# Will this change to a Trainium2 kernel pass its check?

The kernel runs 3 model parts in a row (pythia1b, helium, granmoe) on the 8 cores of one Trainium2 chip. It is written with Tile and Bass and kept as a source tree under src/, which a build step joins into one file. The check builds it, runs it in the instruction-level simulator with the race detector on, and compares the outputs with a reference. The source before the change passes.

## The change

~~~diff
--- a/src/granmoe/body.py
+++ b/src/granmoe/body.py
@@ -32,6 +32,6 @@
     finish.residual(k, 6)
 def late_rows(k):
     p_finish.open_late(k, (5, 0))
-    warm_wide(k, 6, 7, k.a["w_down"][:, 0, :512])
+    warm_wide(k, 6, 3, k.a["w_down"][:, 0, :512])
     k.pieces_late = p_finish.rows_late(k, (5, 0))
 
--- a/src/granmoe/plan.py
+++ b/src/granmoe/plan.py
@@ -4,7 +4,7 @@
 SMALL = 8192
 BUFFERS = [
     ("k_past", "act", 36864, (ROWS, SEQS, LANES * HEAD), BF16, "front", "down_b"),
-    ("v_stage0", "act", 16896, (ROWS, 8, LANES * HEAD), BF16, "singles", "hdown"),
+    ("v_stage0", "w1", 56832, (ROWS, 8, LANES * HEAD), BF16, "singles", "hdown"),
     ("v_stage1", "act", 9216, (ROWS, 6, LANES * HEAD), BF16, "singles", "hdown"),
     ("v_stage2", "act", 45056, (ROWS, 8, LANES * HEAD), BF16, "singles", "hdown"),
     ("v_stage3", "act", 67712, (ROWS, 2, LANES * HEAD), BF16, "singles", "hdown"),
--- a/src/helium/body.py
+++ b/src/helium/body.py
@@ -19,7 +19,6 @@
     k.act.preload_act_table_set("natural_log_exp_and_others")
     opened = finish.residual(k, "early", EARLY_BANK)
     filled = gate_up.together(k, (0, 1, 2))
-    k.folded_early = finish.fold_early(k, EARLY_BANK, opened)
     norm.root(k, ROOT_BANK)
     k.act.preload_act_table_set("silu_and_others")
     gate_up.scale(k, 0, filled)
@@ -27,12 +26,14 @@
     for f in range(4):
         gate_up.join(k, f)
         gate_up.scale(k, f + 2, filled if f == 0 else gate_up.single(k, f + 2))
-    early_rows(k)
+        if f == 2:
+            k.folded_early = finish.fold_early(k, EARLY_BANK, opened)
     gate_up.join(k, 4)
     gate_up.join(k, 5)
     gate_up.scale(k, 6, gate_up.single(k, 6))
+    k.gate_up_done = k.now("pe")
+    early_rows(k)
     gate_up.join(k, 6)
-    k.gate_up_done = k.now("pe")
 def early_rows(k):
     (k.piece_early,) = to_rows(k, k.a["own_early"], [(slice(0, EARLY), k.a["piece_early"])], EARLY_BANK, ("act",), k.folded_early)
 def down_first(k):
--- a/src/pythia1b/plan.py
+++ b/src/pythia1b/plan.py
@@ -28,8 +28,8 @@
     ("recv_b1", "act", 30720, (P, 8, HALF), BF16, "front", "down_a"),
     ("recv_y0", "act", 6144, (P, 8, HALF), BF16, "down_b", "gate_up"),
     ("recv_y1", "act", 9216, (P, 8, HALF), BF16, "down_b", "gate_up"),
-    ("send_early", "w1", 56832, (P, TILES, EARLY), BF16, "down_b", "hdown"),
-    ("recv_early", "act", 16896, (P, 8, 2 * EARLY), BF16, "down_b", "gate_up"),
+    ("send_early", "w1", 56832, (P, TILES, EARLY), BF16, "down_b", "gate_up"),
+    ("recv_early", "act", 16896, (P, 8, 2 * EARLY), BF16, "down_b", "singles"),
     ("send_late", "w1", 26624, (P, TILES, LATE), BF16, "hdown", "decode"),
     ("recv_late", "w1", 42496, (P, 8, 2 * LATE), BF16, "hdown", "decode"),
     ("own_b", "const", 4096, (P, 2, HALF), BF16, "down_b", "decode"),
--- a/src/schedule.py
+++ b/src/schedule.py
@@ -43,11 +43,14 @@
     section.finish("hid_b", k.keys_read)
     section.finish("h_hid h_root", k.joined[6])
     section.finish("w_o w_down recv_x", k.now("pe"))
-    section.finish("h_down", k.now("pe"), *k.stream.marks("h_down"))
+    section.finish("h_down", k.now("pe"))
     for bank in k.banks[:4]:
         section.finish(f"bank{bank.number}", *bank.free)
     section.finish("x w_v w_q w_k h_a h_m w_up", k.up_done)
     section.finish("w_gate h_up_lo h_up_hi h_in0 h_in1 recv_b0 recv_b1", k.gate_up_done)
+    section.finish("rows_8 rows_1 row_trig trig_raw rope_tab rope_tmp junk q_t k_t v_r probs probs_t", k.gate_up_done)
+    section.finish("g_wq g_wk g_wv f_tmp send_b h_sq", k.gate_up_done)
+    section.finish("recv_early own_early fold_tmp", k.piece_early)
     section.finish("k_past", k.keys_read)
     section.finish("hid_a", k.hid_ready[0, 7])
     section.finish("mix_t", k.mixed)
@@ -104,7 +107,7 @@
     h_body.inputs(k)
     exchange.signal(k, "read", k.kept, *k.squared, k.h_in_ready[1, 7])
     h_body.gate_and_up(k)
-    k.stream.feed(g_load.values(k), k.folded_early, k.h_in_ready[1, 7], *k.squared, k.kept, k.keys_read, sent(k, "rows_b"))
+    k.stream.feed(g_load.values(k), k.h_in_ready[1, 7], *k.squared, k.kept, k.keys_read, sent(k, "rows_b"))
     prepare.sort_values(k)
     exchange.signal(k, "gated", k.gate_up_done)
     prepare.clear_parts(k)
~~~

## Review

The change moves early folding and row work in helium, moves v_stage0 into the w1 region, shortens send_early's phases, lengthens recv_early's by one phase, and edits feeds and finish marks. What do the lines of src/schedule.py show about section finishes and the order of phases?

~~~text
$ cat -n src/schedule.py | sed -n '1,80p'
1	from src.common import consts, exchange, store, vectors
2	from src.common.exchange import arrival, row_transfer, sent
3	from src.common.kit import take
4	from src.common.shapes import OWN
5	from src.granmoe import body as g_body
6	from src.granmoe import finish as g_finish
7	from src.granmoe import load as g_load
8	from src.granmoe import prepare
9	from src.granmoe import project
10	from src.helium import body as h_body
11	from src.helium import load as h_load
12	from src.pythia1b import load, norm, prompt, second
13	def run(k):
14	    with k.open("constants", ends=("pool",)):
15	        consts.emit(k)
16	        norm.constants(k)
17	        prepare.constants(k)
18	    with k.open("first") as section:
19	        layer_one(k)
20	        layer_two(k)
21	        finish_first(k, section)
22	        store.rows_landed(k, section, "rows_b")
23	    store.prompt_b(k)
24	    with k.open("second") as section:
25	        forget_first(k)
26	        end_of_layer_two(k)
27	        layer_three(k)
28	        store.rows_landed(k, section, "rows_early")
29	        section.finish("rows_h0", k.pieces_h[0])
30	        section.finish("rows_h1", k.pieces_h[1])
31	        section.finish("g_part recv_z", k.part_z)
32	        section.finish("g_rows", k.residual_kept)
33	        section.finish("rows_late", *k.pieces_late)
34	    store.prompt_early(k)
35	    stored(k, "rows_h0", store.helium_0)
36	    stored(k, "rows_h1", store.helium_1)
37	    stored(k, "rows_late", store.prompt_late)
38	    with k.open("final"):
39	        g_finish.fold(k, 1)
40	        exchange.all_sent(k)
41	    store.decoded(k)
42	def finish_first(k, section):
43	    section.finish("hid_b", k.keys_read)
44	    section.finish("h_hid h_root", k.joined[6])
45	    section.finish("w_o w_down recv_x", k.now("pe"))
46	    section.finish("h_down", k.now("pe"), *k.stream.marks("h_down"))
47	    for bank in k.banks[:4]:
48	        section.finish(f"bank{bank.number}", *bank.free)
49	    section.finish("x w_v w_q w_k h_a h_m w_up", k.up_done)
50	    section.finish("w_gate h_up_lo h_up_hi h_in0 h_in1 recv_b0 recv_b1", k.gate_up_done)
51	    section.finish("k_past", k.keys_read)
52	    section.finish("hid_a", k.hid_ready[0, 7])
53	    section.finish("mix_t", k.mixed)
54	    section.finish("own_b", k.folded_b)
55	    section.finish("f_q f_k f_v", k.weights_folded)
56	    section.finish("keys_t", k.keys_repeated)
57	    section.finish("recv_y0 recv_y1", k.h_in_ready[1, 7])
58	    section.finish("y_last", k.kept)
59	    section.finish("v_past v_stage0 v_stage1 v_stage2 v_stage3", k.values_made)
60	    section.finish("recv_z", k.parts_cleared)
61	    section.finish("g_x g_mix", k.cleared)
62	    section.finish("x_own", k.small["rest"].now())
63	    section.finish("rows_2", k.small["biases"].now())
64	    section.finish_loads("g_wo")
65	    section.finish("send_h", k.now("act"))
66	def forget_first(k):
67	    k.hid_ready, k.joined = {key: None for key in k.hid_ready}, [None] * 7
68	    k.mixed = k.folded_early = k.keys_repeated = k.cleared = k.kept = None
69	def stored(k, rows, out):
70	    with k.open(rows) as section:
71	        store.rows_landed(k, section, rows)
72	    out(k)
73	def layer_one(k):
74	    for sp_half, act_half in zip(load.prompt(k, 0), load.prompt(k, 1)):
75	        k.stream.load(k.sp, *sp_half)
76	        k.stream.load(k.act, *act_half)
77	    vectors.load_gains(k)
78	    vectors.load_small(k)
79	    k.stream.feed(load.projections(k) + load.up(k) + load.out(k))
80	    vectors.load_own(k)
~~~

Lines 18 to 65 call layer_one and layer_two in one section called first (end_of_layer_two stands in second), with finish marks at lines 43 to 65 that name tiles and the events releasing them. In what order do layers two and three run, and where are the values fed and the early exchange signalled?

~~~text
$ cat -n src/schedule.py | sed -n '80,159p'
80	    vectors.load_own(k)
81	    k.stream.feed(g_load.projections(k) + g_load.keys(k))
82	    prompt.projections(k, prompt.front(k))
83	    k.stream.feed(h_load.gate(k) + h_load.up_low(k), k.k_filled)
84	    prompt.attention_and_up(k)
85	    k.hold(k.pool, k.softmax_done)
86	    project.clear(k)
87	    second.up_first_half(k)
88	    k.stream.feed(h_load.up_high(k), k.up_done)
89	    second.down_second_half(k)
90	    second.turn_keys(k)
91	    k.folded_b = [second.gather_half_b(k, lane) for lane in range(2)][-1]
92	    prepare.repeat_keys(k)
93	    second.down_early(k, range(0, 16, 2))
94	    second.send_early(k)
95	    second.turn_half_b(k, second.RESIDUAL_BANK)
96	    halves = [row_transfer(k.a["piece_b"][:, n, :], k.a["rows_b"][:, n]) for n in range(2)]
97	    exchange.to_root(k, [exchange.Job("rows_b", halves, (*k.pieces_b, arrival(k, "y1")))])
98	    k.stream.feed(h_load.down(k) + g_load.output(k), arrival(k, "y1"), sent(k, "y1"), sent(k, "part_early"))
99	    project.keep_residual(k)
100	    prepare.load_library(k)
101	    h_body.squares(k, 0)
102	    h_body.squares(k, 1)
103	def layer_two(k):
104	    h_body.inputs(k)
105	    exchange.signal(k, "read", k.kept, *k.squared, k.h_in_ready[1, 7])
106	    h_body.gate_and_up(k)
107	    k.stream.feed(g_load.values(k), k.folded_early, k.h_in_ready[1, 7], *k.squared, k.kept, k.keys_read, sent(k, "rows_b"))
108	    prepare.sort_values(k)
109	    exchange.signal(k, "gated", k.gate_up_done)
110	    prepare.clear_parts(k)
111	    h_body.down_first(k)
112	    exchange.gather(k, "x", k.a["send_x"], k.a["recv_x"], k.shared, arrival(k, "read"))
113	    early = exchange.Job("rows_early", [row_transfer(k.a["piece_early"], k.a["rows_early"])], (k.piece_early, arrival(k, "gated")))
114	    exchange.to_root(k, [early])
115	def end_of_layer_two(k):
116	    take(h_body.down_lane(k, 0))
117	    h_body.send_lane(k, 0)
118	def layer_three(k):
119	    lane_1 = h_body.down_lane(k, 1)
120	    take(lane_1, 2)
121	    g_body.decode(k, lane_1)
122	    second.send_late(k, k.late_parts, arrival(k, "gated"))
123	    g_body.late_rows(k)
124	    z = exchange.Job("z", [(lambda rank: k.a["recv_z"][:, rank, :], k.a["g_part"])], (k.part_z,), from_root=False)
125	    rows = [from_first_columns(k, f"rows_h{n}", k.pieces_h[n]) for n in range(2)]
126	    exchange.to_root(k, [*rows, z, from_first_columns(k, "rows_late", *k.pieces_late)])
127	def from_first_columns(k, rows, *ready):
128	    return exchange.Job(rows, [row_transfer(k.a[rows][:, :OWN], k.a[rows])], ready, from_root=False)
~~~

Lines 107 to 113 show the values fed after gate_and_up and the signal gated sent on gate_up_done; the layer order is given by the calls at lines 19 to 27. Which buffers, with what region, offset, size and phases, lie beside v_stage0 in the granmoe plan?

~~~text
$ cat -n src/granmoe/plan.py | sed -n '1,70p'
1	from src.common.arena import BF16, F32
2	from src.common.shapes import P
3	from src.granmoe.config import COLUMNS, HEAD, LANES, NEW, PADDED, PAIRS, ROWS, SEQS, TILES
4	SMALL = 8192
5	BUFFERS = [
6	    ("k_past", "act", 36864, (ROWS, SEQS, LANES * HEAD), BF16, "front", "down_b"),
7	    ("v_stage0", "act", 16896, (ROWS, 8, LANES * HEAD), BF16, "singles", "hdown"),
8	    ("v_stage1", "act", 9216, (ROWS, 6, LANES * HEAD), BF16, "singles", "hdown"),
9	    ("v_stage2", "act", 45056, (ROWS, 8, LANES * HEAD), BF16, "singles", "hdown"),
10	    ("v_stage3", "act", 67712, (ROWS, 2, LANES * HEAD), BF16, "singles", "hdown"),
11	    ("v_past", "w1", 44544, (ROWS, LANES, SEQS * HEAD), BF16, "hdown", "decode"),
12	    ("g_wq", "act", 49152, (P, TILES, 2 * HEAD), BF16, "front", "up"),
13	    ("g_wk", "act", 51200, (P, TILES, HEAD), BF16, "front", "up"),
14	    ("g_wv", "act", 52224, (P, TILES, HEAD), BF16, "front", "up"),
15	    ("f_tmp", "act", 53248, (P, 2, TILES * HEAD), F32, "front", "up"),
16	    ("g_wo", "w2", 28672, (P, 2, 1024), BF16, "down_b", "final"),
17	    ("keys_t", "act", 49152, (P, PAIRS, COLUMNS), BF16, "down_b", "decode"),
18	    ("f_q", "act", 57984, (P, TILES, 2, 2 * HEAD), BF16, "front", "decode"),
19	    ("f_k", "act", 62080, (P, TILES, 2 * HEAD), BF16, "front", "decode"),
20	    ("f_v", "act", 64128, (P, TILES, 2 * HEAD), BF16, "front", "decode"),
21	    ("recv_z", "w1", 38400, (P, 8, 256), BF16, "hdown", "final"),
22	    ("g_trig", "const", 3264, (P, 2, 32), BF16, "front", "final"),
23	    ("row_trig", "const", 1472, (1, 2, 32), BF16, "front", "front"),
24	    ("parity", "const", 2816, (P, PAIRS, 2, 2), F32, "front", "final"),
25	    ("pick_new", "const", 3008, (NEW + 1, P), BF16, "front", "final"),
26	    ("g_x", "const", 3392, (P, TILES, PADDED), BF16, "up", "decode"),
27	    ("g_sq", "w1", SMALL + 512, (P, TILES, SEQS), BF16, "hdown", "decode"),
28	    ("g_root", "w1", SMALL + 896, (P, SEQS), F32, "hdown", "decode"),
29	    ("g_mask", "w1", SMALL + 992, (P, PAIRS, 2, 2), F32, "hdown", "decode"),
30	    ("g_q", "w1", SMALL + 1184, (P, PAIRS, 2, 2), BF16, "hdown", "decode"),
31	    ("g_ktmp", "w1", SMALL + 1280, (P, PAIRS, 2), F32, "hdown", "decode"),
32	    ("g_v", "w1", SMALL + 1376, (P, SEQS), F32, "hdown", "decode"),
33	    ("g_top", "w1", SMALL + 1472, (P, 2, 48), F32, "hdown", "decode"),
34	    ("g_diff", "w1", SMALL + 1856, (P, LANES, 48), F32, "hdown", "decode"),
35	    ("g_p", "w1", SMALL + 2624, (P, LANES, 48), BF16, "hdown", "decode"),
36	    ("g_tmp", "w1", SMALL + 3008, (P, 3, 48), F32, "hdown", "decode"),
37	    ("g_mix", "const", 3904, (P, 16, 2, 2), BF16, "up", "decode"),
38	    ("g_part", "w1", SMALL + 3584, (P, 256), BF16, "hdown", "final"),
39	    ("g_rows", "w1", SMALL + 4096, (P, 256), F32, "hdown", "final"),
40	    ("g_out", "w1", SMALL + 5120, (P, 256), BF16, "hdown", "final"),
41	]
~~~

Which buffers in src are placed in w1 or act, with which offsets, shapes and first and last phases, so that overlaps with v_stage0 at w1 56832 can be worked out, and where is the order of the phases defined?

~~~text
$ grep -rnE '"(w1|act)", [0-9]+|PHASES|^(P|TILES|EARLY|LATE|HALF|ROWS|SEQS|LANES|HEAD|OWN)\b.*=' src
src/common/arena.py:6:PHASES = ("front", "qk", "attend", "up", "down_b", "down_a", "gate_up", "singles", "hdown", "decode", "final")
src/common/arena.py:15:        self.span = range(PHASES.index(first), PHASES.index(last) + 1)
src/common/shapes.py:1:P = 128
src/common/shapes.py:5:HALF = 192
src/common/shapes.py:6:EARLY, LATE = 128, 64
src/common/shapes.py:7:TILES = 16
src/common/shapes.py:8:OWN = 256
src/pythia1b/config.py:2:HEAD = 256
src/pythia1b/config.py:7:ROWS = 3
src/pythia1b/config.py:8:LANES = 8
src/pythia1b/plan.py:4:    ("x", "w1", 0, (P, 3, 2048), BF16, "front", "front"),
src/pythia1b/plan.py:5:    ("w_v", "w1", 12288, (P, 2, 2048), BF16, "front", "qk"),
src/pythia1b/plan.py:6:    ("w_q", "w1", 20480, (P, 2, 2048), BF16, "front", "qk"),
src/pythia1b/plan.py:7:    ("w_k", "w1", 28672, (P, 2, 2048), BF16, "front", "qk"),
src/pythia1b/plan.py:8:    ("h_a", "w1", 36864, (P, TILES, T), BF16, "front", "qk"),
src/pythia1b/plan.py:9:    ("h_m", "w1", 49280, (P, TILES, T), BF16, "front", "up"),
src/pythia1b/plan.py:13:    ("hid_b", "act", 0, (P, 8, HALF), BF16, "attend", "down_b"),
src/pythia1b/plan.py:14:    ("hid_a", "act", 3072, (P, 8, HALF), BF16, "up", "decode"),
src/pythia1b/plan.py:15:    ("q_t", "act", 6144, (P, 2, T), BF16, "qk", "attend"),
src/pythia1b/plan.py:16:    ("k_t", "act", 7680, (P, 2, T), BF16, "qk", "attend"),
src/pythia1b/plan.py:17:    ("trig_raw", "act", 9216, (32, 2, T // 32, 32), BF16, "front", "qk"),
src/pythia1b/plan.py:18:    ("junk", "act", 12288, (P, 2048), BF16, "front", "front"),
src/pythia1b/plan.py:19:    ("v_r", "act", 13824, (P, 3, OWN), BF16, "qk", "attend"),
src/pythia1b/plan.py:20:    ("probs", "act", 11520, (P, 3, T), BF16, "attend", "attend"),
src/pythia1b/plan.py:21:    ("probs_t", "act", 9216, (P, 3, T), BF16, "attend", "attend"),
src/pythia1b/plan.py:22:    ("mix_t", "act", 15360, (P, 2, T), BF16, "attend", "decode"),
src/pythia1b/plan.py:23:    ("rope_tab", "act", 16896, (64, 2, T), BF16, "front", "attend"),
src/pythia1b/plan.py:24:    ("rope_tmp", "act", 18432, (64, 2, T), F32, "attend", "attend"),
src/pythia1b/plan.py:25:    ("x_own", "act", 66176, (P, 3, OWN), BF16, "front", "decode"),
src/pythia1b/plan.py:26:    ("send_b", "act", 21504, (P, TILES, HALF), BF16, "down_b", "down_a"),
src/pythia1b/plan.py:27:    ("recv_b0", "act", 27648, (P, 8, HALF), BF16, "front", "down_a"),
src/pythia1b/plan.py:28:    ("recv_b1", "act", 30720, (P, 8, HALF), BF16, "front", "down_a"),
src/pythia1b/plan.py:29:    ("recv_y0", "act", 6144, (P, 8, HALF), BF16, "down_b", "gate_up"),
src/pythia1b/plan.py:30:    ("recv_y1", "act", 9216, (P, 8, HALF), BF16, "down_b", "gate_up"),
src/pythia1b/plan.py:31:    ("send_early", "w1", 56832, (P, TILES, EARLY), BF16, "down_b", "hdown"),
src/pythia1b/plan.py:32:    ("recv_early", "act", 16896, (P, 8, 2 * EARLY), BF16, "down_b", "gate_up"),
src/pythia1b/plan.py:33:    ("send_late", "w1", 26624, (P, TILES, LATE), BF16, "hdown", "decode"),
src/pythia1b/plan.py:34:    ("recv_late", "w1", 42496, (P, 8, 2 * LATE), BF16, "hdown", "decode"),
src/pythia1b/plan.py:37:    ("fold_tmp", "act", 12288, (P, 2, 2 * EARLY), F32, "down_b", "decode"),
src/pythia1b/plan.py:38:    ("piece_b", "act", 67712, (96, 2, OWN), BF16, "down_a", "gate_up"),
(83 lines in all)
~~~

The grep gave the phase order front to final, send_early at w1 56832, and recv_early at act 16896, but only 40 of 83 lines. How does src/common/arena.py place tiles, detect overlaps of offset and phase, and order a reuse of bytes within one section?

~~~text
$ cat -n src/common/arena.py | sed -n '1,80p'
1	import math
2	from contextlib import contextmanager
3	from concourse import mybir
4	BF16, F32 = mybir.dt.bfloat16, mybir.dt.float32
5	WIDTH = {BF16: 2, F32: 4}
6	PHASES = ("front", "qk", "attend", "up", "down_b", "down_a", "gate_up", "singles", "hdown", "decode", "final")
7	ZONES = {"const": (0, 6656), "w1": (6656, 61568), "w2": (68224, 32768), "w3": (100992, 40960), "act": (141952, 70400)}
8	TOTAL = 212736
9	BANKS = 8
10	class Buffer:
11	    def __init__(self, name, zone, offset, shape, dtype, first, last):
12	        self.name, self.shape, self.dtype = name, shape, dtype
13	        self.bytes = math.prod(shape[1:]) * WIDTH[dtype]
14	        self.start = ZONES[zone][0] + offset
15	        self.span = range(PHASES.index(first), PHASES.index(last) + 1)
16	        assert offset % 32 == 0 and offset + self.bytes <= ZONES[zone][1], f"{name}: does not fit its zone"
17	    def clashes(self, other):
18	        bytes_meet = self.start < other.start + other.bytes and other.start < self.start + self.bytes
19	        return bytes_meet and self.span.start < other.span.stop and other.span.start < self.span.stop
20	class Arena:
21	    def __init__(self, nc, base, banks, plans):
22	        self.nc, self.base, self.bank = nc, base, banks
23	        self.buffers = {}
24	        for plan in plans:
25	            for row in plan:
26	                new = Buffer(*row)
27	                assert new.name not in self.buffers, f"{new.name}: placed twice"
28	                for old in self.buffers.values():
29	                    assert not new.clashes(old), f"{new.name} and {old.name} share bytes in one phase"
30	                self.buffers[new.name] = new
31	        self.tensors, self.touched = {}, set()
32	    def __getitem__(self, name):
33	        self.touched.add(name)
34	        return self.whole(name)
35	    def whole(self, name):
36	        if name.startswith("bank"):
37	            return self.bank[int(name[4:])][:, :]
38	        if name not in self.tensors:
39	            b = self.buffers[name]
40	            self.tensors[name] = self.nc.alloc_sbuf_tensor_at(name, list(b.shape), b.dtype, offset=self.base + b.start)
41	        return self.tensors[name][tuple(slice(None) for _ in self.buffers[name].shape)]
42	    def f32(self, bank, parts, *dims):
43	        self.touched.add(f"bank{bank}")
44	        flat = self.bank[bank][:parts, : math.prod(dims)]
45	        return _shaped(flat, dims)
46	    def bf16(self, bank, parts, *dims):
47	        self.touched.add(f"bank{bank}")
48	        n = math.prod(dims)
49	        flat = self.bank[bank][:parts, : (n + 1) // 2].bitcast(BF16)
50	        return _shaped(flat[:, :n], dims)
51	def _shaped(flat, dims):
52	    if len(dims) == 1:
53	        return flat
54	    names = "abcd"[: len(dims)]
55	    pattern = f"p ({' '.join(names)}) -> p {' '.join(names)}"
56	    return flat.rearrange(pattern, **dict(zip(names[1:], dims[1:])))
57	@contextmanager
58	def open_arena(nc, plans):
59	    from contextlib import ExitStack
60	    with ExitStack() as stack:
61	        base = -(-nc.sbuf_base // 32) * 32
62	        stack.enter_context(nc.sbuf_tensor("arena_slab", [128, TOTAL // 4], F32))
63	        banks = [stack.enter_context(nc.psum_tensor(f"bank{b}", [128, 512], F32)) for b in range(BANKS)]
64	        yield Arena(nc, base, banks, plans)
~~~

The grep gave 40 of 83 lines, with no helium line among them. Which buffers does the helium plan place in w1 and act, at which offsets and phases, and which of these meet w1 56832 or act 16896?

~~~text
$ grep -rnE '"(w1|act|w2)", |^[A-Z, ]+ = |_BANK' src/helium
src/helium/down.py:3:FIRST = 168
src/helium/body.py:7:DOWN_BANKS = (0, 1, 2, 3)
src/helium/body.py:8:EARLY_BANK, ROOT_BANK = 1, 7
src/helium/body.py:9:LAST_BANK = 7
src/helium/body.py:20:    opened = finish.residual(k, "early", EARLY_BANK)
src/helium/body.py:22:    k.folded_early = finish.fold_early(k, EARLY_BANK, opened)
src/helium/body.py:23:    norm.root(k, ROOT_BANK)
src/helium/body.py:37:    (k.piece_early,) = to_rows(k, k.a["own_early"], [(slice(0, EARLY), k.a["piece_early"])], EARLY_BANK, ("act",), k.folded_early)
src/helium/body.py:40:        down.product(k, d, DOWN_BANKS[d], range(6))
src/helium/body.py:42:        bank = LAST_BANK if d == 7 else DOWN_BANKS[d % 4]
src/helium/body.py:46:        bank = DOWN_BANKS[n % 4]
src/helium/norm.py:15:    k.squared += (k.done("act", k.act.activation(k.a["h_sq"][:, lane], k.a[f"recv_y{lane}"], ACT.Square)),)
src/helium/config.py:1:HIDDEN = 880
src/helium/config.py:3:WIDTH = 2048
src/helium/plan.py:4:BUFFERS = [
src/helium/plan.py:5:    ("w_gate", "w1", 0, (P, 8, 2 * HIDDEN), BF16, "attend", "singles"),
src/helium/plan.py:6:    ("h_up_lo", "w1", 28160, (P, 6, 2 * HIDDEN), BF16, "attend", "singles"),
src/helium/plan.py:7:    ("h_up_hi", "w1", 49280, (P, 2, 2 * HIDDEN), BF16, "down_b", "singles"),
src/helium/plan.py:8:    ("h_down", "w2", 0, (P, 7, 2048), BF16, "down_b", "hdown"),
src/helium/plan.py:9:    ("h_sq", "act", 21504, (P, 2, 8, HALF), BF16, "gate_up", "gate_up"),
src/helium/plan.py:10:    ("h_in0", "act", 27648, (P, 8, HALF), BF16, "gate_up", "singles"),
src/helium/plan.py:11:    ("h_in1", "act", 30720, (P, 8, HALF), BF16, "gate_up", "singles"),
src/helium/plan.py:12:    ("h_hid", "act", 0, (P, 7, HALF), BF16, "gate_up", "hdown"),
src/helium/plan.py:13:    ("h_root", "act", 14336, (P, HALF), F32, "gate_up", "singles"),
src/helium/plan.py:14:    ("h_tmp0", "act", 33792, (P, 2, HALF), F32, "gate_up", "singles"),
src/helium/plan.py:15:    ("h_tmp1", "act", 35328, (P, 2, HALF), F32, "gate_up", "singles"),
src/helium/plan.py:16:    ("send_h", "act", 21504, (P, TILES, HALF), BF16, "hdown", "decode"),
src/helium/plan.py:18:    ("recv_h0", "act", 27648, (P, 8, HALF), BF16, "hdown", "decode"),
src/helium/plan.py:19:    ("recv_h1", "act", 30720, (P, 8, HALF), BF16, "hdown", "decode"),
src/helium/plan.py:20:    ("recv_x", "act", 6144, (P, 8, 192), BF16, "hdown", "decode"),
src/helium/plan.py:22:    ("own_h", "act", 14336, (P, 2, HALF), BF16, "decode", "decode"),
src/helium/plan.py:23:    ("rows_h0", "w1", 0, (96, 2048), BF16, "hdown", "final"),
src/helium/plan.py:24:    ("rows_h1", "w1", 4096, (96, 2048), BF16, "hdown", "final"),
src/helium/gate_up.py:4:BANKS = (0, 2, 3, 4, 5, 6, 7)
src/helium/gate_up.py:13:ORDER = [(lane, i) for lane in range(2) for i in range(6)] + [(lane, i) for i in (6, 7) for lane in range(2)]
src/helium/gate_up.py:40:    k.gated[f] = k.done("act", k.act.activation(tmp[:, 0, :], tmp[:, 0, :], ACT.Silu))
~~~

In the granmoe plan v_stage0 lies at act 16896 from singles to hdown. Which order do gate_and_up, fold_early and early_rows have in src/helium/body.py, and on which engine and bank do they stand before the down projections?

~~~text
$ cat -n src/helium/body.py | sed -n '1,70p'
1	from src.common import exchange
2	from src.common.exchange import arrival, sent
3	from src.common.fold import to_rows
4	from src.common.shapes import EARLY
5	from src.helium import down, gate_up, norm
6	from src.pythia1b import finish
7	DOWN_BANKS = (0, 1, 2, 3)
8	EARLY_BANK, ROOT_BANK = 1, 7
9	LAST_BANK = 7
10	def squares(k, lane):
11	    norm.squares(k, lane, sent(k, "part_b0"), sent(k, "part_b1"))
12	def inputs(k):
13	    k.h_in_ready = {}
14	    for lane in range(2):
15	        norm.scale_input(k, lane)
16	    norm.add_squares(k)
17	def gate_and_up(k):
18	    k.joined, k.gated = [None] * 7, [None] * 7
19	    k.act.preload_act_table_set("natural_log_exp_and_others")
20	    opened = finish.residual(k, "early", EARLY_BANK)
21	    filled = gate_up.together(k, (0, 1, 2))
22	    k.folded_early = finish.fold_early(k, EARLY_BANK, opened)
23	    norm.root(k, ROOT_BANK)
24	    k.act.preload_act_table_set("silu_and_others")
25	    gate_up.scale(k, 0, filled)
26	    gate_up.scale(k, 1, filled)
27	    for f in range(4):
28	        gate_up.join(k, f)
29	        gate_up.scale(k, f + 2, filled if f == 0 else gate_up.single(k, f + 2))
30	    early_rows(k)
31	    gate_up.join(k, 4)
32	    gate_up.join(k, 5)
33	    gate_up.scale(k, 6, gate_up.single(k, 6))
34	    gate_up.join(k, 6)
35	    k.gate_up_done = k.now("pe")
36	def early_rows(k):
37	    (k.piece_early,) = to_rows(k, k.a["own_early"], [(slice(0, EARLY), k.a["piece_early"])], EARLY_BANK, ("act",), k.folded_early)
38	def down_first(k):
39	    for d in range(3):
40	        down.product(k, d, DOWN_BANKS[d], range(6))
41	    for d in range(8):
42	        bank = LAST_BANK if d == 7 else DOWN_BANKS[d % 4]
43	        down.keep_part(k, d, bank, down.product(k, d, bank, range(6, 7) if d < 3 else range(7)), "act")
44	def down_lane(k, lane):
45	    for n, d in enumerate(range(8 + lane, 16, 2)):
46	        bank = DOWN_BANKS[n % 4]
47	        down.keep_part(k, d, bank, down.product(k, d, bank, range(7)), "dve" if n % 2 else "act")
48	        yield
49	def send_lane(k, lane):
50	    send = exchange.lane_of(k.a["send_h"], lane)
51	    exchange.scatter(k, f"part_h{lane}", send, k.a[f"recv_h{lane}"], k.now("act"), k.now("dve"), arrival(k, "gated"))
~~~

Bodies show early_rows moves past gate_up_done; arena.py lines 17 to 19 show only byte-and-phase clash checks, and v_stage0 would follow send_early at w1 56832. Hazards: a lost wait on folded_early, bank 3 in warm_wide, gated sent before early_rows, weakened finish marks. Which bank does warm_wide write, and who holds bank 3 then?

~~~text
$ cat -n src/granmoe/body.py | sed -n '1,60p'
1	from src.common.fold import to_rows
2	from src.common.kit import take
3	from src.common.shapes import OWN
4	from src.common.warm import warm_wide
5	from src.granmoe import attend, finish, project
6	from src.helium import body as h_body
7	from src.helium import finish as h_finish
8	from src.pythia1b import finish as p_finish
9	from src.pythia1b import second
10	FILL = 2
11	def decode(k, lane_1):
12	    k.act.preload_act_table_set("natural_log_exp_and_others")
13	    late, lane_0 = second.down_late(k, (0, 1, 2, 3)), h_finish.fold_on_dve(k, 0)
14	    squared = project.inputs(k, 6)
15	    take(lane_1)
16	    h_body.send_lane(k, 1)
17	    project.root(k, 4, squared)
18	    projected = project.products(k, 5)
19	    take(late, FILL)
20	    project.keep(k, 5, projected)
21	    scored = attend.scores(k, 4)
22	    powers = attend.powers(k, 4, attend.top(k, 4, scored))
23	    take(late)
24	    k.late_parts = k.now("act")
25	    take(lane_0)
26	    folded = h_finish.fold(k, 1, 0)
27	    attend.sums(k, (6, 5), powers)
28	    halves = [(slice(96 * n, 96 * n + 96), k.a[f"rows_h{n}"][:, :OWN]) for n in range(2)]
29	    k.pieces_h = to_rows(k, k.a["own_h"], halves, 2, ("act", "dve"), folded, k.folded_h)
30	    mixed = attend.mix(k, 1)
31	    k.part_z = attend.output(k, 4, mixed)
32	    finish.residual(k, 6)
33	def late_rows(k):
34	    p_finish.open_late(k, (5, 0))
35	    warm_wide(k, 6, 7, k.a["w_down"][:, 0, :512])
36	    k.pieces_late = p_finish.rows_late(k, (5, 0))
~~~

Line 35 passes 6 and 7 to warm_wide, but those lines did not show which argument is a bank or who holds bank 3. Another hazard is that down_first covers d 0 to 7 while h_down loses its stream marks in finish_first. Where are the h_down loads, marks, feed, finish and warm_wide, and who mentions the moved tiles?

~~~text
$ grep -rnE 'h_down|\.marks|def (marks|feed|finish|finish_loads|warm_wide|part|values|sort_values|rows_late|open_late)\(|v_stage|warm_wide\(|send_early"|send_early\b.*k\.a|part_early|k\.a\["(recv|own)_early"|fold_tmp' src
src/schedule.py:46:    section.finish("h_down", k.now("pe"), *k.stream.marks("h_down"))
src/schedule.py:59:    section.finish("v_past v_stage0 v_stage1 v_stage2 v_stage3", k.values_made)
src/schedule.py:98:    k.stream.feed(h_load.down(k) + g_load.output(k), arrival(k, "y1"), sent(k, "y1"), sent(k, "part_early"))
src/common/warm.py:6:def warm_wide(k, count, bank, moving):
src/common/stream.py:14:    def marks(self, name):
src/common/stream.py:16:    def feed(self, loads, *after):
src/common/order.py:25:    def finish(self, names, *marks):
src/common/order.py:28:    def finish_loads(self, names):
src/common/order.py:30:            self.finished[name] = self.k.stream.marks(name)
src/common/fold.py:9:    tmp = k.a["fold_tmp"][:, :, :width]
src/pythia1b/project.py:6:def values(k, d):
src/pythia1b/plan.py:31:    ("send_early", "w1", 56832, (P, TILES, EARLY), BF16, "down_b", "hdown"),
src/pythia1b/plan.py:37:    ("fold_tmp", "act", 12288, (P, 2, 2 * EARLY), F32, "down_b", "decode"),
src/pythia1b/finish.py:31:    return _add(k, "b", lane, bank, k.a["fold_tmp"][:, 0, :HALF], opened)
src/pythia1b/finish.py:33:    k.hold(k.dve, arrival(k, "part_early"))
src/pythia1b/finish.py:34:    take(sum_parts(k, k.a["recv_early"]))
src/pythia1b/finish.py:35:    return [_add(k, "early", j, bank, k.a["fold_tmp"][:, 0, j * EARLY : (j + 1) * EARLY], opened) for j in range(2)][-1]
src/pythia1b/finish.py:36:def open_late(k, banks):
src/pythia1b/finish.py:42:def rows_late(k, banks):
src/pythia1b/second.py:41:        mlp.down_tiles(k, [d, d + 1], 0, EARLY_TOKENS, (5, 6, 7, 4)[d // 2 % 4], k.a["send_early"][:, d : d + 2, :])
src/pythia1b/second.py:43:    exchange.scatter(k, "part_early", both_lanes(k.a["send_early"]), k.a["recv_early"], k.now("act"), arrival(k, "y1"))
src/granmoe/body.py:35:    warm_wide(k, 6, 7, k.a["w_down"][:, 0, :512])
src/granmoe/plan.py:7:    ("v_stage0", "act", 16896, (ROWS, 8, LANES * HEAD), BF16, "singles", "hdown"),
src/granmoe/plan.py:8:    ("v_stage1", "act", 9216, (ROWS, 6, LANES * HEAD), BF16, "singles", "hdown"),
src/granmoe/plan.py:9:    ("v_stage2", "act", 45056, (ROWS, 8, LANES * HEAD), BF16, "singles", "hdown"),
src/granmoe/plan.py:10:    ("v_stage3", "act", 67712, (ROWS, 2, LANES * HEAD), BF16, "singles", "hdown"),
src/granmoe/prepare.py:44:def sort_values(k):
src/granmoe/prepare.py:47:        k.hold(k.dve, k.loaded[f"v_stage{n}"])
src/granmoe/prepare.py:48:        source = k.a[f"v_stage{n}"].rearrange("p b (l e) -> p l b e", l=LANES)
src/granmoe/attend.py:68:    k.hold(k.pe, mixed, *k.stream.marks("g_wo"))
src/granmoe/load.py:8:def values(k):
src/granmoe/load.py:9:    return [(f"v_stage{n}", k.a[f"v_stage{n}"], _past(k, "v_past")[:, seqs]) for n, seqs in enumerate(STAGES)]
src/helium/down.py:10:        k.hold(k.pe, k.loaded[f"h_down{f}"], k.joined[f])
src/helium/down.py:12:        cols = k.a["h_down"][:rows, f, :].rearrange("p (i q j) -> p i j q", i=8, j=2)[:, i, j, :]
src/helium/body.py:37:    (k.piece_early,) = to_rows(k, k.a["own_early"], [(slice(0, EARLY), k.a["piece_early"])], EARLY_BANK, ("act",), k.folded_early)
src/helium/plan.py:8:    ("h_down", "w2", 0, (P, 7, 2048), BF16, "down_b", "hdown"),
src/helium/finish.py:8:    own = k.dve.tensor_tensor(k.a["own_h"][:, j, :], k.a["fold_tmp"][:, 0, :HALF], k.a["own_b"][:, j, :], ALU.add)
src/helium/load.py:16:        loads.append((f"h_down{f}", k.a["h_down"][:rows, f, :], w[128 * f : 128 * f + rows, :]))
~~~

src/helium/down.py line 10 holds the PE on loaded h_down f, and src/helium/load.py line 16 loads each f, so the PE itself waits for those loads; warm_wide takes count then bank. What does finish do with its marks in src/common/order.py, and what happens to tiles with no finish?

~~~text
$ cat -n src/common/order.py | sed -n '1,75p'
1	from typing import NamedTuple
2	ENGINES = ("pe", "act", "dve", "pool", "sp")
3	class Mark(NamedTuple):
4	    sem: object
5	    value: int
6	    section: str | None
7	class Count:
8	    def __init__(self, k, name, step=1):
9	        self.k, self.sem, self.step, self.value = k, k.tc.alloc_semaphore(name), step, 0
10	    def mark(self, inst):
11	        inst.then_inc(self.sem, self.step)
12	        self.value += self.step
13	        return self.now()
14	    def now(self):
15	        return Mark(self.sem, self.value, self.k.section.name)
16	class Bank:
17	    def __init__(self, number):
18	        self.number, self.free = number, ()
19	class Past(dict):
20	    def __missing__(self, name):
21	        return None
22	class Section:
23	    def __init__(self, k, name, ends):
24	        self.k, self.name, self.ends, self.finished = k, name, ends, {}
25	    def finish(self, names, *marks):
26	        for name in names.split():
27	            self.finished[name] = marks
28	    def finish_loads(self, names):
29	        for name in names.split():
30	            self.finished[name] = self.k.stream.marks(name)
31	    def __enter__(self):
32	        k = self.k
33	        assert k.section is None
34	        k.section, k.seen = self, {}
35	        for count in k.all_counts():
36	            count.value = 0
37	        for bank in k.banks:
38	            bank.free = ()
39	        k.a.touched.clear()
40	        k.loaded = Past()
41	        self.done = {}
42	        k.tc.no_sync_barrier()
43	        self.critical = k.tc.tile_critical(name=self.name, done=self.done)
44	        self.critical.__enter__()
45	        return self
46	    def __exit__(self, kind, value, trace):
47	        k = self.k
48	        if kind is None:
49	            self.list_done()
50	        k.section = None
51	        stop = self.critical.__exit__(kind, value, trace)
52	        if kind is None:
53	            k.tc.no_sync_barrier()
54	        return stop
55	    def list_done(self):
56	        k = self.k
57	        ends = [k.counts[name].now() for name in self.ends if k.counts[name].value]
58	        lists = {(m.sem, m.value): [] for marks in self.finished.values() for m in marks}
59	        free = {f"bank{b.number}": b.free for b in k.banks}
60	        for name in sorted(k.a.touched):
61	            marks = self.finished.get(name) or free.get(name) or ends
62	            for mark in marks:
63	                assert mark.section == self.name, f"{name}: finished at a mark of section {mark.section}"
64	                lists.setdefault((mark.sem, mark.value), []).append(k.a.whole(name))
65	        for c in k.all_counts():
66	            if c.value:
67	                lists.setdefault((c.sem, c.value), [])
68	        self.done.update(lists)
69	def hold(k, engine, marks):
70	    for mark in marks:
71	        if mark is None:
72	            continue
73	        assert mark.section in (None, k.section.name), f"a mark of section {mark.section} is waited for in {k.section.name}"
74	        key = (id(engine), id(mark.sem))
75	        if k.seen.get(key, 0) < mark.value:
~~~

order.py lines 55 to 67 give each touched tile its finish marks, else bank free or ends; named marks replace that default. Bank 3 and the byte reuse by v_stage0 stay open. Do warm_wide and the banks helper hold bank.free before writing, and does stream.feed hold its after marks on every load queue?

~~~text
$ grep -rnE '\.free\b|banks\[|moving|\bafter\b|in loads|self\.(queue|loads|engines?|pending|rings?|fed)|def (take_bank|open_bank|bank|marks|load|feed|sent)\b|hold\((self|k\.pe|k\.sp|queue|engine|k, )' src/common
src/common/warm.py:6:def warm_wide(k, count, bank, moving):
src/common/warm.py:9:        k.pe.matmul(k.a.f32(bank, P, 512), k.a["ident"], moving, start=True, stop=True)
src/common/kit.py:22:    def hold(self, engine, *marks):
src/common/kit.py:23:        hold(self, engine, marks)
src/common/kit.py:32:    def bank(self, number):
src/common/kit.py:33:        self.hold(self.pe, *self.banks[number].free)
src/common/kit.py:34:        self.banks[number].free = ()
src/common/kit.py:36:        self.banks[number].free += marks
src/common/stream.py:7:    def load(self, queue, name, out, in_, *after):
src/common/stream.py:10:        k.hold(queue, *after)
src/common/stream.py:12:            k.hold(queue, slot.now())
src/common/stream.py:14:    def marks(self, name):
src/common/stream.py:16:    def feed(self, loads, *after):
src/common/stream.py:17:        for name, out, in_ in loads:
src/common/stream.py:18:            self.load(self.k.sp, name, out, in_, *after)
src/common/order.py:18:        self.number, self.free = number, ()
src/common/order.py:38:            bank.free = ()
src/common/order.py:59:        free = {f"bank{b.number}": b.free for b in k.banks}
src/common/order.py:69:def hold(k, engine, marks):
src/common/vectors.py:43:    k.hold(k.pe, k.small["gains"].now())
src/common/vectors.py:52:    k.hold(k.pe, k.small["biases"].now())
src/common/fold.py:21:    k.hold(k.pe, *ready)
src/common/fold.py:22:    outs = [k.a.bf16(bank, n, len(pieces), 2, P)[:, m] if one else k.a.bf16(banks[m], n, 2, P) for m in range(len(pieces))]
src/common/exchange.py:11:def _open(k, name, after):
src/common/exchange.py:13:    k.hold(k.pool, *after)
src/common/exchange.py:15:def _send(k, name, out, in_, after, **pattern):
src/common/exchange.py:16:    port = _open(k, name, after)
src/common/exchange.py:22:    after: tuple
src/common/exchange.py:36:            for mark in job.after:
src/common/exchange.py:54:def sent(k, name):
src/common/exchange.py:56:def signal(k, name, *after):
src/common/exchange.py:57:    port = _open(k, name, after)
src/common/exchange.py:60:def scatter(k, name, send, recv, *after):
src/common/exchange.py:61:    _send(k, name, recv, send, after, rearrange="R p S t -> S p R t")
src/common/exchange.py:66:def gather(k, name, mine, every, *after):
src/common/exchange.py:67:    _send(k, name, every, mine, after, repeat="R p f -> S p R f")
src/common/store.py:5:    k.hold(k.sp, arrival(k, rows), *more)
~~~

Stream.py lines 16 to 18 put each fed load on k.sp, so the sp hold on sent part_early precedes the v_stage0 load. warm.py lines 7 and 8 are unprinted, so bank 3 is open. Is there a k.bank call there, which PE holds stand elsewhere, and where are rows_early, own_early and piece_early placed?

~~~text
$ grep -rnE 'k\.bank\(|range\(count|"(rows|own|piece)_(early|late)", "|hold\(k\.pe|k\.kept\(|\.holds\(' src
src/common/warm.py:3:    k.bank(bank)
src/common/warm.py:4:    for _ in range(count):
src/common/warm.py:7:    k.bank(bank)
src/common/warm.py:8:    for _ in range(count):
src/common/vectors.py:42:    k.bank(bank)
src/common/vectors.py:43:    k.hold(k.pe, k.small["gains"].now())
src/common/vectors.py:51:    k.bank(bank)
src/common/vectors.py:52:    k.hold(k.pe, k.small["biases"].now())
src/common/fold.py:20:        k.bank(b)
src/common/fold.py:21:    k.hold(k.pe, *ready)
src/pythia1b/spread.py:9:    k.hold(k.pe, k.normed[n])
src/pythia1b/spread.py:11:        k.bank(bank_of(pair))
src/pythia1b/mlp.py:9:    k.hold(k.pe, k.loaded[f"w_up{d // 4}"], k.h_m_ready[d])
src/pythia1b/mlp.py:13:    k.bank(bank)
src/pythia1b/mlp.py:20:        k.bank(bank)
src/pythia1b/mlp.py:41:        k.hold(k.pe, k.loaded[name], ready)
src/pythia1b/mlp.py:46:    k.bank(bank)
src/pythia1b/project.py:9:        k.bank(0)
src/pythia1b/project.py:10:        k.bank(1)
src/pythia1b/project.py:11:    k.hold(k.pe, k.h_a_ready[d], k.loaded[f"w_v{d // 8}"])
src/pythia1b/project.py:18:    k.hold(k.pe, k.loaded[f"{name}{d // 8}"])
src/pythia1b/project.py:21:            k.bank(bank + e)
src/pythia1b/rope.py:4:    k.bank(bank)
src/pythia1b/rope.py:5:    k.hold(k.pe, ready)
src/pythia1b/plan.py:36:    ("own_early", "const", 4864, (P, 2, EARLY), BF16, "gate_up", "singles"),
src/pythia1b/plan.py:39:    ("piece_early", "act", 69504, (P, OWN), BF16, "gate_up", "hdown"),
src/pythia1b/plan.py:41:    ("rows_early", "w1", 28672, (P, 2048), BF16, "hdown", "final"),
src/pythia1b/plan.py:42:    ("rows_late", "w1", 32768, (LATE, 2048), BF16, "hdown", "final"),
src/pythia1b/finish.py:12:    k.bank(bank)
src/pythia1b/finish.py:13:    k.hold(k.pe, k.small["rest"].now())
src/pythia1b/finish.py:38:        k.bank(bank)
src/pythia1b/finish.py:43:    k.hold(k.pe, arrival(k, "part_late"))
src/pythia1b/attend.py:8:    k.bank(bank)
src/pythia1b/attend.py:9:    k.hold(k.pe, *k.turned, k.q_made[1], k.k_made[1])
src/pythia1b/attend.py:31:    k.bank(bank)
src/pythia1b/attend.py:32:    k.hold(k.pe, divided)
src/pythia1b/attend.py:41:    k.bank(bank)
src/pythia1b/attend.py:42:    k.hold(k.pe, k.v_ready, copied)
src/granmoe/project.py:16:    k.bank(bank)
src/granmoe/project.py:17:    k.hold(k.pe, k.kept)
(67 lines in all)
~~~

The grep showed k.bank(bank) at warm.py line 7, own_early in const at 4864, piece_early at act 69504, and rows_early at w1 28672 from hdown; it printed 40 of 67 lines. Prepare.py lines 45 and 46 and the rest of src/pythia1b/plan.py stayed unread. Does the check on the changed kernel pass?

## Verdict

1. The change moves fold_early and early_rows later, lets gated go out without waiting for early_rows, moves v_stage0 onto send_early's bytes, warms bank 3, and alters finish marks.
2. v_stage0 starts at w1 56832. send_early held 16*128*2 = 4096 bytes there through hdown, so arena.py lines 17 to 29 had kept other plans out. stream.py lines 16 to 18 load on k.sp, where schedule.py line 98 already holds sent part_early before line 107 loads the values.
3. Without v_stage0 at act 16896, the feed no longer needs folded_early for recv_early. Whether v_stage2 needed that wait was not shown; likely not.
4. gated no longer implies the PE part of early_rows. It admits recv_h0, recv_h1, recv_late and rows_early; the last (w1 28672) lies over h_up_lo, likely read by the PE before gate_up_done. own_early is in const, and rows_early still waits for piece_early.
5. Bank 3: warm.py line 7 calls k.bank, and kit.py line 33 holds the PE on its free marks.
6. h_down: down.py line 10 holds the PE on each load, so the PE mark likely covers the removed stream marks.
7. The new finish marks replace the ends (order.py line 61). piece_early follows folded_early; the older tiles likely ended before gate_up_done, which stays open.
8. The weightiest risk, the reused send_early bytes, is ordered on sp; unread plan lines leave recv_early's longer span slightly open. The kernel likely passes.

Forecast: passes.

## The check

~~~text
tile_stack_pythia1b_helium_granmoe.py: 42 modules, 1700 lines
Relative error of output 0 in the simulator: 4.123e-03
Relative error of output 1 in the simulator: 4.885e-03
Relative error of output 2 in the simulator: 4.939e-03
1 passed
~~~

## What the pass rests on

The check passed, with relative errors between 4.123e-03 and 4.939e-03. The sp hold on sent part_early at src/schedule.py line 98 is the candidate, since v_stage0 now overwrites send_early. How does src/common/exchange.py define sent, and does sending rows_b already wait for earlier sends?

~~~text
$ cat -n src/common/exchange.py | sed -n '1,75p'
1	from typing import NamedTuple
2	from concourse.libnrt import PhysicalAddress
3	from concourse.replica_groups import get_dma_mask_from_physical, logical_to_physical_core_id
4	from src.common.order import Mark
5	from src.common.shapes import CORES, OWN
6	NODE_CORES, ALL_ENGINES = 128, 16
7	class Port:
8	    def __init__(self, k, name):
9	        self.arrived, self.sent = (k.tc.alloc_semaphore(f"{kind}_{name}") for kind in ("arrived", "sent"))
10	        self.total, self.own = 0, k.pool.remote_dma_broadcast_local_sem_inc
11	def _open(k, name, after):
12	    port = k.ports[name] = Port(k, name)
13	    k.hold(k.pool, *after)
14	    return port
15	def _send(k, name, out, in_, after, **pattern):
16	    port = _open(k, name, after)
17	    inst = k.pool.remote_dma_broadcast_einops(out, in_, port.arrived, port.sent, **pattern)
18	    port.total = inst.ins.remote_sem_inc()
19	class Job(NamedTuple):
20	    name: str
21	    transfers: list
22	    after: tuple
23	    from_root: bool = True
24	def to_root(k, jobs):
25	    ports = [Port(k, job.name) for job in jobs]
26	    for port, job in zip(ports, jobs):
27	        senders = range(0 if job.from_root else 1, CORES)
28	        port.total, port.own = sum(_engines(r) for r in senders) * len(job.transfers), ALL_ENGINES * len(job.transfers)
29	        k.ports[job.name] = port
30	    for arm in k.pool.switch_core_id(n=NODE_CORES):
31	        rank = arm.logical % CORES
32	        root = PhysicalAddress.from_phys(logical_to_physical_core_id(arm.logical - rank))
33	        mask = get_dma_mask_from_physical(arm.pa.phys, root.phys)
34	        assert mask.bit_count() == _engines(rank)
35	        for port, job in zip(ports, jobs):
36	            for mark in job.after:
37	                k.pool.wait_ge(mark.sem, mark.value)
38	            sent = 0
39	            if rank or job.from_root:
40	                for to, source in job.transfers:
41	                    k.pool.remote_dma(to(rank), source, port.arrived, port.sent, root.pnc, root.rid, mask)
42	                    sent += _engines(rank)
43	            if rank:
44	                k.pool.sem_inc(port.arrived, port.total)
45	            if sent < port.own:
46	                k.pool.sem_inc(port.sent, port.own - sent)
47	def all_sent(k):
48	    for name in k.ports:
49	        k.hold(k.pool, sent(k, name))
50	def _engines(rank):
51	    return ALL_ENGINES if rank < CORES // 2 else 8
52	def arrival(k, name):
53	    return Mark(k.ports[name].arrived, k.ports[name].total, None)
54	def sent(k, name):
55	    return Mark(k.ports[name].sent, k.ports[name].own, None)
56	def signal(k, name, *after):
57	    port = _open(k, name, after)
58	    inst = k.pool.remote_sem_update_broadcast(port.arrived, port.sent)
59	    port.total = inst.ins.remote_sem_inc()
60	def scatter(k, name, send, recv, *after):
61	    _send(k, name, recv, send, after, rearrange="R p S t -> S p R t")
62	def lane_of(ap, lane):
63	    return ap.rearrange("p (i j) t -> p j i t", j=2)[:, lane]
64	def both_lanes(ap):
65	    return ap.rearrange("p (i j) t -> p i (j t)", j=2)
66	def gather(k, name, mine, every, *after):
67	    _send(k, name, every, mine, after, repeat="R p f -> S p R f")
68	def row_transfer(piece, rows):
69	    return lambda rank: rows[:, rank * OWN : (rank + 1) * OWN], piece
~~~

sent at exchange.py line 54 is a mark on the port's own sent semaphore, and to_root lines 36 to 37 wait only for each job's own marks, so rows_b holds no sent of part_early. Which lines of the docs say whether transfers of one DMA queue are ordered among themselves?

~~~text
$ grep -rnE '[Rr]ace.?([Dd]etect|[Cc]ond)|(FIFO|fifo|in.order).*(DMA|dma|queue)|(DMA|dma|queue).*(FIFO|fifo|in.order|not ordered|unordered)' docs
(library or docs, not printed)
~~~

docs/trainium-docs/engines/05-dma-engines.md line 425 says that, inside a single queue of a single SDMA engine, a completed later descriptor means that an earlier one is done reading, though perhaps not writing, and that DMAs on different engines have no order; whether sent rows_b would cover a missing part_early wait stays open. The moved gate_up_done is the other candidate. What do sort_values and clear_parts in src/granmoe/prepare.py wait for before they write over w1?

~~~text
$ cat -n src/granmoe/prepare.py | sed -n '28,75p'
28	                last = k.pe.transpose(half, keys, k.a["ident"][:ROWS, :ROWS])
29	    k.keys_read = k.done("pe", last)
30	    return k.keys_read
31	def keep_keys(k, group, bank, transposed, engine):
32	    on, copy = (k.dve, k.dve.tensor_copy) if engine == "dve" else (k.act, k.act.copy)
33	    k.hold(on, transposed)
34	    pairs = k.a["keys_t"][:, group * GROUP : (group + 1) * GROUP, :PAST]
35	    k.release(bank, k.done(engine, copy(pairs, k.a.bf16(bank, P, GROUP, PAST))))
36	def repeat_keys(k):
37	    k.hold(k.pool, *k.keys_made)
38	    k.keys_repeated = k.done("pool", k.pool.tensor_copy(k.a["keys_t"][:, :, PAST:], k.a["keys_t"][:, :, : COLUMNS - PAST]))
39	def load_library(k):
40	    k.settle("pool", k.pool.partition_all_reduce(k.a["row_sum"][:, 0, :], k.a["row_max"][:, 0, :], P, bass_isa.ReduceOp.max))
41	def clear_parts(k):
42	    k.hold(k.pool, k.gate_up_done)
43	    k.parts_cleared = k.settle("pool", k.pool.memset(k.a["recv_z"], 0.0))
44	def sort_values(k):
45	    k.hold(k.dve, k.gate_up_done)
46	    for n, seqs in enumerate(STAGES):
47	        k.hold(k.dve, k.loaded[f"v_stage{n}"])
48	        source = k.a[f"v_stage{n}"].rearrange("p b (l e) -> p l b e", l=LANES)
49	        sorted_ = k.a["v_past"].rearrange("p l (b e) -> p l b e", b=SEQS)[:, :, seqs, :]
50	        k.values_made = k.done("dve", k.dve.tensor_copy(sorted_, source))
51	def _turned(k, w, out):
52	    by_cos, by_sin = (k.a["f_tmp"][:, n, :].rearrange("p (d h e) -> p d h e", d=TILES, h=2) for n in range(2))
53	    k.hold(k.dve, k.now("dve"))
54	    for n, product in enumerate((by_cos, by_sin)):
55	        trig = k.a["g_trig"][:, n, :].unsqueeze(1).unsqueeze(1).broadcast_to([P, TILES, 2, 32])
56	        yield k.done("dve", k.dve.tensor_tensor(product, w.rearrange("p d (h e) -> p d h e", h=2), trig, ALU.mult))
57	    c, s = by_cos, by_sin
58	    k.hold(k.dve, k.now("dve"))
59	    yield k.done("dve", k.dve.tensor_tensor(c[:, :, 0, :], c[:, :, 0, :], s[:, :, 1, :], ALU.subtract))
60	    yield k.done("dve", k.dve.tensor_tensor(c[:, :, 1, :], c[:, :, 1, :], s[:, :, 0, :], ALU.add))
61	    k.hold(k.dve, k.now("dve"))
62	    yield from _gained(k, k.a["f_tmp"][:, 0, :].rearrange("p (d m) -> p d m", d=TILES), out)
63	def _gained(k, w, out):
64	    gain = k.a["gains"][:, GAIN_G : GAIN_G + TILES].unsqueeze(2).broadcast_to([P, TILES, HEAD])
65	    for copy in range(2):
66	        yield k.done("dve", k.dve.tensor_tensor(out[:, :, copy * HEAD : (copy + 1) * HEAD], w, gain, ALU.mult))
67	def fold_weights(k):
68	    k.hold(k.dve, k.biases_made, k.loaded["g_wq"])
69	    for g in range(2):
70	        yield from _turned(k, k.a["g_wq"][:, :, g * HEAD : (g + 1) * HEAD], k.a["f_q"][:, :, g, :])
71	    k.hold(k.dve, k.loaded["g_wk"])
72	    yield from _turned(k, k.a["g_wk"], k.a["f_k"])
73	    k.hold(k.dve, k.loaded["g_wv"])
74	    yield from _gained(k, k.a["g_wv"], k.a["f_v"])
~~~

prepare.py lines 41 to 45 show that the pool clears recv_z at w1 38400 after a hold on gate_up_done, and sort_values holds the DVE on it. Does gate_up.single for f equal to 6 read h_up_lo on the PE, and which holds stand in src/helium/gate_up.py?

~~~text
$ cat -n src/helium/gate_up.py | sed -n '1,60p'
1	from src.common.kit import ACT, ALU
2	from src.common.shapes import HALF
3	from src.helium.config import tile_rows
4	BANKS = (0, 2, 3, 4, 5, 6, 7)
5	def _weights(k, name, i, lane, f):
6	    if name == "w_gate":
7	        block, load = k.a["w_gate"][:, i, :], f"w_gate{i}"
8	    elif i < 6:
9	        block, load = k.a["h_up_lo"][:, i, :], f"h_up_lo{i}"
10	    else:
11	        block, load = k.a["h_up_hi"][:, i - 6, :], f"h_up_hi{i - 6}"
12	    return block.rearrange("p (j c) -> p j c", j=2)[:, lane, 128 * f : 128 * f + tile_rows(f)], k.loaded[load]
13	ORDER = [(lane, i) for lane in range(2) for i in range(6)] + [(lane, i) for i in (6, 7) for lane in range(2)]
14	def _product(k, f, which, lane, i):
15	    w, loaded = _weights(k, ("w_gate", "h_up")[which], i, lane, f)
16	    k.hold(k.pe, k.h_in_ready[lane, i], loaded)
17	    out, first, last = k.a.f32(BANKS[f], tile_rows(f), 2, HALF)[:, which, :], (lane, i) == ORDER[0], (lane, i) == ORDER[-1]
18	    return k.pe.matmul(out, w, k.a[f"h_in{lane}"][:, i, :], start=first and which == 0, stop=last, skip_group_check=True)
19	def together(k, tiles):
20	    for f in tiles:
21	        k.bank(BANKS[f])
22	    for lane, i in ORDER:
23	        for f in tiles:
24	            for which in range(2):
25	                inst = _product(k, f, which, lane, i)
26	    return k.done("pe", inst)
27	def single(k, f):
28	    k.bank(BANKS[f])
29	    for which in range(2):
30	        for lane, i in ORDER:
31	            inst = _product(k, f, which, lane, i)
32	    return k.done("pe", inst)
33	def scale(k, f, filled):
34	    rows = tile_rows(f)
35	    tmp, root = k.a[f"h_tmp{f % 2}"][:rows], k.a["h_root"][:rows].unsqueeze(1).broadcast_to([rows, 2, HALF])
36	    k.hold(k.dve, filled, k.root_ready, k.joined[f - 2] if f > 1 else None)
37	    scaled = k.done("dve", k.dve.tensor_tensor(tmp, k.a.f32(BANKS[f], rows, 2, HALF), root, ALU.mult))
38	    k.release(BANKS[f], scaled)
39	    k.hold(k.act, scaled)
40	    k.gated[f] = k.done("act", k.act.activation(tmp[:, 0, :], tmp[:, 0, :], ACT.Silu))
41	def join(k, f):
42	    tmp = k.a[f"h_tmp{f % 2}"][: tile_rows(f)]
43	    k.hold(k.dve, k.gated[f])
44	    k.joined[f] = k.done("dve", k.dve.tensor_tensor(k.a["h_hid"][: tile_rows(f), f, :], tmp[:, 0, :], tmp[:, 1, :], ALU.mult))
~~~

src/helium/gate_up.py lines 27 to 32 run single on the PE with which 0 and 1, so f equal to 6 reads h_up_lo, and line 16 holds the PE only on inputs and loads. The change now takes gate_up_done directly after that product. Does the check fail when the mark is taken just before it?

gate_up_done guards the PE's reads of h_up_lo in gate_up.single for f equal to 6. clear_parts holds the pool on this mark alone and then clears recv_z at w1 38400, inside h_up_lo, which starts at 28160 and holds 6*2*880*2 = 21120 bytes, so ends at 49280. Taken before single, the mark covers the PE only through tile 5, and the race detector should report the pool's memset against the PE's matmul reads of h_up_lo as unordered.

~~~diff
--- a/src/helium/body.py
+++ b/src/helium/body.py
@@ -30,8 +30,8 @@
             k.folded_early = finish.fold_early(k, EARLY_BANK, opened)
     gate_up.join(k, 4)
     gate_up.join(k, 5)
+    k.gate_up_done = k.now("pe")
     gate_up.scale(k, 6, gate_up.single(k, 6))
-    k.gate_up_done = k.now("pe")
     early_rows(k)
     gate_up.join(k, 6)
 def early_rows(k):
~~~

The build should succeed, and the simulator should stop with a RaceCondition between the pool's memset of recv_z and a PE matmul reading h_up_lo; a race with a peer's row write over the same weights is the less likely first report.

~~~text
tile_stack_pythia1b_helium_granmoe.py: 42 modules, 1700 lines
E   concourse.bass_interp.WorkerRaceCondition: Worker process crashed during simulation: 1 (exit code 1), 2 (exit code 1), 3 (exit code 1), 4 (exit code 1), 5 (exit code 1), 6 (exit code 1), 7 (exit code 1), 8 (exit code 1)
E   Worker 1 raised bass_rust.RaceCondition: Single-core race (core 0)
E   READ(timed_kernel/h_up_lo_665) without proper synchronization with prior op WRITE(timed_kernel/recv_z_3081) which is Pool instruction #33, but this READ is only synchronized with Pool instructions through #27.
E   Prior Instruction I-3082 :  PL Memset out=[dt.bfloat16@timed_kernel/recv_z_3081_set:[[2048, 128], [1, 2048]]] mode=Const constant=0  update:S[count_pool]++1 layer=timed_kernel
E   Current Instruction I-3026 :  PE Matmult out=[dt.float32@bank7_set+192:[[512, 112], [1, 192]]] in=[dt.bfloat16@timed_kernel/h_in0_2686_set+576:[[1536, 128], [1, 192]], dt.bfloat16@timed_kernel/h_up_lo_665_set+6048:[[10560, 128], [1, 112]]] start_tensor_calc=False stop_tensor_calc=False tile_size=(128, 128) tile_position=(0, 0)  layer=timed_kernel
E   Prior WRITE AP: PhysicalAccessPattern(ap=[[2048, 128], [1, 2048]], offset=0, dtype=dt.bfloat16, dynamic_ap_info=None, memref='timed_kernel/recv_z_3081', memsetref='timed_kernel/recv_z_3081_set', shape_register=None, bass_ap=None)
E   Current READ AP: PhysicalAccessPattern(ap=[[10560, 128], [1, 112]], offset=6048, dtype=dt.bfloat16, dynamic_ap_info=None, memref='timed_kernel/h_up_lo_665', memsetref='timed_kernel/h_up_lo_665_set', shape_register=None, bass_ap=None)
E   Shadow view of prior WRITE:1507
E   Shadow view of current READ:1508
E   Prior Instruction Traceback:
E     File "test_sim_stack_pythia1b_helium_granmoe.py", line 1161, in test_tile_stack_pythia1b_helium_granmoe
E       _rtest()
E     File "test_sim_stack_pythia1b_helium_granmoe.py", line 867, in test_tile_stack_pythia1b_helium_granmoe
E       _ret = tile_stack_pythia1b_helium_granmoe_kernel(tc, ins, outs)
E     File "src/main.py:23, in tile_stack_pythia1b_helium_granmoe_kernel
E       schedule__run(k)
E     File "src/schedule.py:20, in schedule__run
E       schedule__layer_two(k)
E     File "src/schedule.py:113, in schedule__layer_two
E       granmoe_prepare__clear_parts(k)
E     File "src/granmoe/prepare.py:43, in granmoe_prepare__clear_parts
E       k.parts_cleared = k.settle("pool", k.pool.memset(k.a["recv_z"], 0.0))
E   Current Instruction Traceback:
E     File "test_sim_stack_pythia1b_helium_granmoe.py", line 1161, in test_tile_stack_pythia1b_helium_granmoe
E       _rtest()
E     File "test_sim_stack_pythia1b_helium_granmoe.py", line 867, in test_tile_stack_pythia1b_helium_granmoe
E       _ret = tile_stack_pythia1b_helium_granmoe_kernel(tc, ins, outs)
E     File "src/main.py:23, in tile_stack_pythia1b_helium_granmoe_kernel
E       schedule__run(k)
E     File "src/schedule.py:20, in schedule__run
E       schedule__layer_two(k)
E     File "src/schedule.py:109, in schedule__layer_two
E       helium_body__gate_and_up(k)
E     File "src/helium/body.py:34, in helium_body__gate_and_up
E       helium_gate_up__scale(k, 6, helium_gate_up__single(k, 6))
E     File "src/helium/gate_up.py:31, in helium_gate_up__single
E       inst = helium_gate_up___product(k, f, which, lane, i)
E     File "src/helium/gate_up.py:18, in helium_gate_up___product
E       return k.pe.matmul(out, w, k.a[f"h_in{lane}"][:, i, :], start=first and which == 0, stop=last, skip_group_check=True)
E   caused by RuntimeError: in instruction I-3026: OpDebugInfo(OpDebugInfoData { op_name: None, tensorizer_id: None, filename: Some("tile_stack_pythia1b_helium_granmoe.py"), lineno: Some(768), bass_funcname: Some("helium_gate_up___product"), kernel_name: Some("test_tile_stack_pythia1b_helium_granmoe:timed_kernel"), 
E   (The other workers' errors are in this exception's `raised`, and on stderr.)
1 failed
~~~

## Why

In src/helium/body.py the changed kernel, like the source before it, takes gate_up_done after gate_up.single for tile 6, so the mark covers the PE's reads of h_up_lo, although early_rows now follows it. clear_parts in src/granmoe/prepare.py names that mark for the pool before it clears recv_z, whose w1 bytes lie inside h_up_lo. With the mark taken before that product, the run stopped with a RaceCondition between the pool's memset of recv_z and a PE matmul's read of h_up_lo. The runs do not isolate the other parts of the change. Where gate_up_done was taken after tile 6's product, the check passed; where it was taken before, the clearing of recv_z raced with that product's reads.

Read before the verdict: src/schedule.py:1-80, src/schedule.py:80-159, src/granmoe/plan.py:1-70, src/common/arena.py:1-80, src/helium/body.py:1-70, src/granmoe/body.py:1-60, src/common/order.py:1-75.
